# Will this change to a Trainium2 kernel pass its check?

The kernel runs 3 model parts in a row (ditxl, bertb, codegen350) on the 8 cores of one Trainium2 chip. It is written with Tile and Bass and kept as a source tree under src/, which a build step joins into one file. The check builds it, runs it in the instruction-level simulator with the race detector on, and compares the outputs with a reference. The source before the change passes.

## The change

~~~diff
--- a/src/bertb/config.py
+++ b/src/bertb/config.py
@@ -8,6 +8,6 @@
     return rank if rank < 6 else rank - 6
 B_V, B_O, G_A, B_A, B_DOWN, G_M, B_M, B_Q, B_K = 0, 6, 12, 18, 24, 30, 36, 42, 44
 C_GA, C_BA, C_UP, C_DOWN, ROWS = 46, 54, 62, 66, 74
-BROWS, WQKV, WO = 17, 19, 22
-WUP, WDN = (23, 24, 25, 26), (27, 28, 29, 33)
+BROWS, WQKV, WO = 20, 22, 25
+WUP, WDN = (26, 27, 28, 29), (30, 31, 32, 36)
 
--- a/src/bertb/load.py
+++ b/src/bertb/load.py
@@ -3,7 +3,7 @@
 ROW_DMAS = 11
 def rows(k):
     t, act = k.t, k.act
-    act.wait_ge(k.s.su_pool, 8)
+    act.wait_ge(k.s.su_pool, 9)
     for at, name, n in (
         (c.B_V, "bertb_b_v", 6), (c.B_O, "bertb_b_o", 6), (c.G_A, "bertb_g_a", 6), (c.B_A, "bertb_b_a", 6), (c.B_DOWN, "bertb_b_down", 6),
         (c.G_M, "bertb_g_m", 6), (c.B_M, "bertb_b_m", 6), (c.C_GA, "codegen350_g_a", 8), (c.C_BA, "codegen350_b_a", 8),
@@ -17,7 +17,7 @@
         at = slice(128 * c.pair(rank), 128 * c.pair(rank) + 128)
         small = [(t.b_rows[i : i + 2, :64], g("b_" + n)[at].rearrange("(h e) -> h e", e=64)) for i, n in ((c.B_Q, "q"), (c.B_K, "k"))]
         return small + [(t.b_wqkv[:, i], g("w_" + n)[:, at].rearrange("(k p) n -> p k n", p=128)) for i, n in enumerate("qkv")]
-    k.sp.wait_ge(k.s.su_pool, 8)
+    k.sp.wait_ge(k.s.su_pool, 9)
     issue_by_rank(k, c.BROWS, 5, mine)
     issue(k, c.WO, [(t.b_wo[:], g("w_o").rearrange("(k p) n -> p k n", p=128))])
 def cut(k, i):
--- a/src/codegen350/config.py
+++ b/src/codegen350/config.py
@@ -5,5 +5,5 @@
 EPS = 1e-5
 PIECE = 24
 GROUP = 8
-KEYS, WO, WQKV, VALUES, WUP, WDN = (32, 34, 30, 31), 35, 36, (39, 40, 41, 42), 43, 44
+KEYS, WO, WQKV, VALUES, WUP, WDN = (35, 37, 33, 34), 38, 39, (42, 43, 44, 45), 46, 47
 
--- a/src/common/sems.py
+++ b/src/common/sems.py
@@ -1,6 +1,6 @@
 from src.common.stream import NAMES as STREAM
 DITXL = (
-    "rows_m rows_d co_pe co_dve md_pe md_act md_dve md_h md_ha x_m1 x_m2 sd_pe sd_dve sd_act x_st ln_nm ln_ev ln_evd ln_tp qk_pe qk_act qk_dve own_pe own_dve "
+    "rows_m rows_1 rows_d co_pe co_dve md_pe md_act md_dve md_h md_ha x_m1 x_m2 sd_pe sd_dve sd_act x_st ln_nm ln_ev ln_evd ln_tp qk_pe qk_act qk_dve own_pe own_dve "
     "x_mix0 x_mix1 op_pe op_dve op_act x_h2_00 x_h2_01 x_h2_02 x_h2_10 x_h2_11 x_h2_12 up_pe up_act dn_pe dn_dve "
     "x_ff_00 x_ff_01 x_ff_02 x_ff_10 x_ff_11 x_ff_12 rd_pe rd_dve "
     "ro_pe ro_act x_y0_0 x_y0_1"
--- a/src/common/setup.py
+++ b/src/common/setup.py
@@ -1,15 +1,16 @@
 from src.common.kernel import ALU
 def constants(k):
     t, pool, s = k.t, k.pool, k.s
+    pool.memset(t.d_cond[:], 0.0).then_inc(s.su_pool, 1)
     pool.memset(t.d_rows[:], 0.0).then_inc(s.su_pool, 1)
     pool.memset(t.ident[:], 0.0).then_inc(s.su_pool, 1)
-    pool.wait_ge(s.su_pool, 2)
+    pool.wait_ge(s.su_pool, 3)
     pool.affine_select(out=t.ident[:], in_=t.ident[:], pattern=[[-1, 128]], compare_op=ALU.not_equal, fill=1.0, base=0, channel_multiplier=1).then_inc(s.su_pool, 1)
-    pool.wait_ge(s.su_pool, 3)
+    pool.wait_ge(s.su_pool, 4)
     pool.tensor_copy(t.ident_f[:], t.ident[:]).then_inc(s.su_pool, 1)
     pool.memset(t.ones[:], 1.0).then_inc(s.su_pool, 1)
     pool.memset(t.eps6[:], 1e-6).then_inc(s.su_pool, 1)
     pool.memset(t.eps5[:], 1e-5).then_inc(s.su_pool, 1)
     pool.memset(t.b_rows[:], 0.0).then_inc(s.su_pool, 1)
-IDENT = 3
+IDENT = 4
 
--- a/src/ditxl/columns.py
+++ b/src/ditxl/columns.py
@@ -11,7 +11,7 @@
 def second_biases(k):
     t, s = k.t, k.s
     k.dve.wait_ge(s.co_dve, 1)
-    k.dve.tensor_copy(t.d_bm[:], t.d_cols[:, 18:54]).then_inc(s.co_dve, 1)
+    k.dve.tensor_copy(t.d_bm[:], t.d_cols[:, 0:36]).then_inc(s.co_dve, 1)
     k.dve.wait_ge(s.co_dve, 2)
-    k.dve.tensor_scalar(t.d_bm[:, 18:27], t.d_cols[:, 36:45], 1.0, None, ALU.add).then_inc(s.co_dve, 1)
+    k.dve.tensor_scalar(t.d_bm[:, 18:27], t.d_cols[:, 18:27], 1.0, None, ALU.add).then_inc(s.co_dve, 1)
 
--- a/src/ditxl/config.py
+++ b/src/ditxl/config.py
@@ -10,6 +10,6 @@
 PIECES = 3
 AUG = 96
 M1, M2 = 18, 36
-B_MOD, B_O, B_DOWN, B_V, B_UP, B_Q, B_K, ROWS = 0, 54, 63, 72, 81, 86, 88, 90
-XO, WM1, X, WQ, WK, WV, WM2, WO, WUP, WDN, LOADS = 0, 1, 2, 8, 9, 10, 11, 12, 14, 15, 17
+B_MOD, B_O, B_DOWN, B_V, B_UP, B_Q, B_K, ROWS = 0, 36, 45, 54, 63, 68, 70, 72
+XO, WM1, X, WQ, WK, WV, WM2, WO, WUP, WDN, LOADS = 0, 2, 4, 10, 11, 12, 13, 15, 17, 18, 20
 
--- a/src/ditxl/ln1.py
+++ b/src/ditxl/ln1.py
@@ -16,10 +16,10 @@
     if j >= 3:
         pe.wait_ge(s.ln_ev, j - 2)
         pe.wait_ge(s.ln_evd, j - 2)
-    slot = k.bank(2 * (j % 3), 2, BF)
+    slot, xh = k.bank(2 * (j % 3), 2, BF), t.d_xh[:, j % 3, :].rearrange("n (p f) -> n p f", f=c.KC)
     for f in range(c.KC):
         at = 128 * f if f < 5 else 1024 + 128 * (f - 5)
-        last = pe.transpose(slot[:, at : at + 128], t.d_xh[:, j % 3, 128 * f : 128 * f + 128], t.ident[:])
+        last = pe.transpose(slot[:, at : at + 128], xh[:, :, f], t.ident[:])
     last.then_inc(s.ln_tp, 1)
 def empty(k, j):
     t, s, act, dve = k.t, k.s, k.act, k.dve
--- a/src/ditxl/load.py
+++ b/src/ditxl/load.py
@@ -2,11 +2,14 @@
 from src.ditxl import config as c
 def rows(k):
     t, act, g = k.t, k.act, lambda n: k.ins["ditxl_" + n]
-    act.dma_start(t.d_cond[:], g("cond").rearrange("a (k p) -> (a k) p", p=72)).then_inc(k.s.rows_m, 16)
     act.wait_ge(k.s.su_pool, 1)
+    act.dma_start(t.d_cond[0:1, :], g("cond")[:, 0:128]).then_inc(k.s.rows_m, 16)
+    act.dma_start(t.d_cond[1:2, :16], g("cond")[:, 128:144]).then_inc(k.s.rows_m, 16)
+    act.dma_start(t.d_bm1[:], g("b_mod")[0 : 2 * c.D].rearrange("(m p k) -> p m k", m=2, k=c.KC)).then_inc(k.s.rows_1, 16)
+    act.wait_ge(k.s.su_pool, 2)
     r = t.d_rows
     whole = lambda at, v, n: act.dma_start(r[at : at + n, :], v.rearrange("(n p) -> n p", p=128)).then_inc(k.s.rows_d, 16)
-    whole(c.B_MOD, g("b_mod"), 54)
+    whole(c.B_MOD, g("b_mod")[2 * c.D :], 36)
     for i, n in ((c.B_Q, "q"), (c.B_K, "k")):
         act.dma_start(r[i : i + 2, : c.E], g("b_" + n).rearrange("(h e) -> h e", e=c.E)).then_inc(k.s.rows_d, 16)
     whole(c.B_V, g("b_v"), 9)
@@ -15,18 +18,21 @@
     whole(c.B_UP, g("b_up")[0:512], 4)
     act.dma_start(r[c.B_UP + 4 : c.B_UP + 5, :64], g("b_up")[512:576].rearrange("(n p) -> n p", p=64)).then_inc(k.s.rows_d, 16)
 ROW_DMAS = 8
-def loads(k):
+def first(k):
+    t, g = k.t, lambda n: k.ins["ditxl_" + n]
+    x, xr = g("x").rearrange("(p j) d -> p j d", j=c.NT), g("x").rearrange("(h r l) d -> r h l d", h=2, r=8)
+    wm, one = g("w_mod"), 128 * c.M1
+    issue_by_rank(k, c.XO, 2, lambda r: [(t.d_xo[c.L * h : c.L * (h + 1), :], xr[r, h]) for h in range(2)])
+    issue(k, c.WM1, [(t.d_wm1[:], wm[0:128, :one]), (t.d_wm1b[:], wm[128:144, :one])])
+    issue(k, c.X, [(t.d_x[:, j, :], x[:, j, :]) for j in range(c.NT)])
+    issue(k, c.WQ, [(t.d_wqkv[:, i], g("w_" + n).rearrange("(p k) n -> p k n", k=c.KC)) for i, n in enumerate("qkv")])
+def second(k):
     t, g = k.t, lambda n: k.ins["ditxl_" + n]
     kp = lambda w: w.rearrange("(k p) n -> p k n", p=128)
-    x, xr = g("x").rearrange("(p j) d -> p j d", j=c.NT), g("x").rearrange("(h r l) d -> r h l d", h=2, r=8)
-    wm = g("w_mod").rearrange("(k p) n -> p k n", p=72)
-    one = 128 * c.M1
-    issue_by_rank(k, c.XO, 1, lambda r: [(t.d_xo[:], xr[r])])
-    issue(k, c.WM1, [(t.d_wm1[:], wm[:, :, :one])] + [(t.d_x[:, j, :], x[:, j, :]) for j in range(c.NT)])
-    issue(k, c.WQ, [(t.d_wqkv[:, :, i, :], kp(g("w_" + n))) for i, n in enumerate("qkv")])
+    wm, one = g("w_mod"), 128 * c.M1
     k.sp.wait_ge(k.s.md_h, 6)
     k.sp.wait_ge(k.s.md_ha, 3)
-    issue(k, c.WM2, [(t.d_wm2[:], wm[:, :, one:])])
+    issue(k, c.WM2, [(t.d_wm2[:], wm[0:128, one:]), (t.d_wm2b[:], wm[128:144, one:])])
     wo, wdn = kp(g("w_o")), g("w_down")
     issue(k, c.WO, [(t.d_wo[:, :5, :], wo[:, :5, :]), (t.d_wo[:, 5:, :], wo[:, 5:, :]), (t.d_wup[:], kp(g("w_up"))),
                     (t.d_wdn[:, :4, :], kp(wdn[0:512, :])), (t.d_wdn[:64, 4, :], wdn[512:576, :])])
--- a/src/ditxl/mod.py
+++ b/src/ditxl/mod.py
@@ -6,8 +6,8 @@
 def silu(k, bank):
     t, s = k.t, k.s
     k.pe.wait_ge(s.su_pool, IDENT)
-    k.pe.wait_ge(s.rows_m, 16)
-    ps = k.bank(bank, dt=BF)[:72, :2]
+    k.pe.wait_ge(s.rows_m, 32)
+    ps = k.bank(bank, dt=BF)[:, :2]
     k.pe.transpose(ps, t.d_cond[:], t.ident[:2, :2]).then_inc(s.md_pe, 1)
     k.dve.wait_ge(s.md_pe, 1)
     k.dve.tensor_copy(t.d_cc[:], ps).then_inc(s.md_dve, 1)
@@ -18,14 +18,15 @@
     k.dve.wait_ge(s.md_dve, 2)
     k.dve.wait_ge(s.md_act, 1)
     k.dve.scalar_tensor_tensor(t.d_silu[:], t.d_th[:], 1.0, t.d_half[:], ALU.add, ALU.mult).then_inc(s.md_dve, 1)
-def partial(k, bank, w, load, n, mine, rows, every, sem, pe_at, dve_at):
+def partial(k, bank, block, load, n, mine, rows, every, sem, pe_at, dve_at):
     t, s, pe, dve = k.t, k.s, k.pe, k.dve
-    pe.wait_ge(k.ring[load % RING], 16 * (load // RING + 1))
+    for i in (load, load + 1):
+        pe.wait_ge(k.ring[i % RING], 16 * (i // RING + 1))
     pe.wait_ge(s.md_dve, 3)
     ps = k.bank(bank)
     for b in range(n):
-        for j in range(2):
-            last = pe.matmul(ps[:, b : b + 1], w[:, j, 128 * b : 128 * b + 128], t.d_silu[:, j : j + 1], start=j == 0, stop=j == 1)
+        for j, w in enumerate(block(b)):
+            last = pe.matmul(ps[:, b : b + 1], w, t.d_silu[: w.shape[0], j : j + 1], start=j == 0, stop=j == 1)
     last.then_inc(s.md_pe, 1)
     dve.wait_ge(s.md_pe, pe_at + 1)
     dve.tensor_copy(mine[:], ps[:, :n]).then_inc(s.md_dve, 1)
@@ -45,15 +46,16 @@
     last.then_inc(s.md_pe, 1)
 def first(k, bank):
     t = k.t
-    partial(k, bank, t.d_wm1, c.WM1, c.M1, t.d_m1, t.d_m1r, t.d_m1a, k.s.x_m1, 1, 3)
+    block = lambda b: [w[:, c.D * (b // 9) : c.D * (b // 9 + 1)].rearrange("q (p j) -> q p j", j=c.KC)[:, :, b % 9] for w in (t.d_wm1, t.d_wm1b)]
+    partial(k, bank, block, c.WM1, c.M1, t.d_m1, t.d_m1r, t.d_m1a, k.s.x_m1, 1, 3)
 def first_total(k, bank):
     t, s, dve = k.t, k.s, k.dve
     total(k, bank, c.M1, t.d_m1a, s.x_m1, 3)
     ps = k.bank(bank)
     dve.wait_ge(s.md_pe, 4)
-    dve.wait_ge(s.co_dve, 1)
-    dve.tensor_add(t.d_sh1[:], ps[:, 0:9], t.d_cols[:, 0:9]).then_inc(s.md_dve, 1)
-    dve.scalar_tensor_tensor(t.d_sc1[:], ps[:, 9:18], 1.0, t.d_cols[:, 9:18], ALU.add, ALU.add).then_inc(s.md_dve, 1)
+    dve.wait_ge(s.rows_1, 16)
+    dve.tensor_add(t.d_sh1[:], ps[:, 0:9], t.d_bm1[:, 0, :]).then_inc(s.md_dve, 1)
+    dve.scalar_tensor_tensor(t.d_sc1[:], ps[:, 9:18], 1.0, t.d_bm1[:, 1, :], ALU.add, ALU.add).then_inc(s.md_dve, 1)
 def apply_first(k):
     t, s, dve, act = k.t, k.s, k.dve, k.act
     dve.wait_ge(s.md_dve, 7)
@@ -70,12 +72,13 @@
             dve.tensor_scalar(t.d_hT[:, j, :], t.d_xT[:, j, :], sc, sh, ALU.mult, ALU.add).then_inc(s.md_h, 1)
 def second(k, bank):
     t = k.t
-    partial(k, bank, t.d_wm2, c.WM2, c.M2, t.d_m2, t.d_m2r, t.d_m2a, k.s.x_m2, 4, 7)
+    partial(k, bank, lambda b: [w[:, 128 * b : 128 * b + 128] for w in (t.d_wm2, t.d_wm2b)], c.WM2, c.M2, t.d_m2, t.d_m2r, t.d_m2a, k.s.x_m2, 4, 7)
 def second_total(k, bank):
     t, s, dve = k.t, k.s, k.dve
     total(k, bank, c.M2, t.d_m2a, s.x_m2, 7)
     b = t.d_cols
     dve.wait_ge(s.md_pe, 7)
+    dve.wait_ge(s.co_dve, 3)
     dve.tensor_add(t.d_mod[:].rearrange("p m f -> p (m f)"), k.bank(bank)[:, : c.M2], t.d_bm[:]).then_inc(s.md_dve, 1)
     dve.wait_ge(s.md_dve, 10)
     dve.tensor_mul(t.d_mbo[:], t.d_mod[:, 0, :], b[:, c.B_O : c.B_O + 9]).then_inc(s.md_dve, 1)
--- a/src/ditxl/plan.py
+++ b/src/ditxl/plan.py
@@ -7,8 +7,8 @@
     return run(
         at,
         ("d_rows", [ROWS, 128], BF, "load", "ln1"), ("d_cols", [128, ROWS], F32, "ln1", "nout"), ("d_bm", [128, M2], F32, "ln1", "attn"),
-        ("d_cond", [2, 72], BF, "load", "ln1"), ("d_cc", [72, 2], F32, "ln1", "ln1"), ("d_th", [72, 2], F32, "ln1", "ln1"),
-        ("d_half", [72, 2], F32, "ln1", "ln1"), ("d_silu", [72, 2], BF, "ln1", "attn"),
+        ("d_bm1", [128, 2, KC], BF, "load", "ln1"), ("d_cond", [2, 128], BF, "load", "ln1"), ("d_cc", [128, 2], F32, "ln1", "ln1"),
+        ("d_th", [128, 2], F32, "ln1", "ln1"), ("d_half", [128, 2], F32, "ln1", "ln1"), ("d_silu", [128, 2], BF, "ln1", "attn"),
         ("d_m1", [128, M1], F32, "ln1", "ln1"), ("d_m1r", [M1, 128], F32, "ln1", "ln1"),
         ("d_sh1", col, F32, "ln1", "qkv"), ("d_sc1", col, F32, "ln1", "qkv"),
         ("d_m2", [128, M2], F32, "qkv", "attn"), ("d_m2r", [M2, 128], F32, "qkv", "attn"),
@@ -20,11 +20,11 @@
 def early(at):
     x, at = run(at, ("d_x", [128, NT, D], BF, "load", "ln1"), ("d_xh", [128, 3, D], BF, "ln1", "ln1"))
     p, _ = run(x[0][3], ("d_pT", [128, 2, NT, T], BF, "attn", "attn"))
-    xt, at = run(at, ("d_xT", [128, KC, T], BF, "ln1", "ln1"), ("d_wm1", [72, 2, 128 * M1], BF, "load", "ln1"))
-    w, _ = run(xt[0][3], ("d_wm2", [72, 2, 128 * M2], BF, "qkv", "attn"))
+    xt, at = run(at, ("d_xT", [128, KC, T], BF, "ln1", "ln1"), ("d_wm1", [128, 128 * M1], BF, "load", "ln1"), ("d_wm1b", [16, 128 * M1], BF, "load", "ln1"))
+    w, _ = run(xt[0][3], ("d_wm2", [128, 128 * M2], BF, "qkv", "attn"), ("d_wm2b", [16, 128 * M2], BF, "qkv", "attn"))
     rest, at = run(
         at,
-        ("d_hT", [128, KC, T], BF, "ln1", "qkv"), ("d_wqkv", [128, KC, 3, 144], BF, "load", "qkv"),
+        ("d_hT", [128, KC, T], BF, "ln1", "qkv"), ("d_wqkv", [128, 3, KC, 144], BF, "load", "qkv"),
         *((f"d_{n}T{h}", [128, T], BF, "load", "attn") for n in "qk" for h in range(2)), ("d_vA", [128, NT, 2, E + 1], BF, "load", "attn"),
     )
     return x + p + xt + w + rest, at
--- a/src/ditxl/qkv.py
+++ b/src/ditxl/qkv.py
@@ -21,7 +21,7 @@
     for j in range(c.KC):
         if (i, h) == (0, 0):
             pe.wait_ge((s.md_h, s.md_h, s.md_ha)[j % 3], (2 * (j // 3) + 1, 2 * (j // 3) + 2, j // 3 + 1)[j % 3])
-        w = t.d_wqkv[:, j, i, c.E * h : c.E * h + c.E]
+        w = t.d_wqkv[:, i, j, c.E * h : c.E * h + c.E]
         for a, n in ((0, 512), (512, 256)):
             last = pe.matmul(ps[: c.E, a : a + n], w, t.d_hT[:, j, a : a + n], start=j == 0, stop=j == c.KC - 1)
     last.then_inc(s.qk_pe, 1)
@@ -34,7 +34,7 @@
     for i in range(3):
         for j in range(c.KC):
             n = 128 * (3 * u + i)
-            last = pe.matmul(ps[:, 144 * i : 144 * i + 144], t.d_hT[:, j, n : n + 128], t.d_wqkv[:, j, 2, :], start=j == 0, stop=j == c.KC - 1)
+            last = pe.matmul(ps[:, 144 * i : 144 * i + 144], t.d_hT[:, j, n : n + 128], t.d_wqkv[:, 2, j, :], start=j == 0, stop=j == c.KC - 1)
     last.then_inc(s.qk_pe, 1)
 def empty_q(k, h):
     t, s, act = k.t, k.s, k.act
--- a/src/ditxl/stats.py
+++ b/src/ditxl/stats.py
@@ -5,7 +5,8 @@
 from src.ditxl import config as c
 def own(k, bank):
     t, s, pe, dve = k.t, k.s, k.pe, k.dve
-    dve.wait_ge(k.ring[c.XO % RING], 16 * (c.XO // RING + 1))
+    for i in (c.XO, c.XO + 1):
+        dve.wait_ge(k.ring[i % RING], 16 * (i // RING + 1))
     for b in range(3):
         last = dve.bn_stats(t.d_st[:, b, :], t.d_xo[:, 384 * b : 384 * b + 384])
     last.then_inc(s.sd_dve, 1)
--- a/src/stream_order.py
+++ b/src/stream_order.py
@@ -4,19 +4,19 @@
 from src.ditxl import load as d
 def stream(k):
     s, wait = k.s, k.sp.wait_ge
-    d.loads(k)
+    d.first(k)
+    d.second(k)
     b.first(k)
-    b.up(k, 0), b.up(k, 1)
+    b.up(k, 0)
     wait(s.x_mix0, RECV)
     wait(s.at_pv, 2)
-    b.up(k, 2)
+    b.up(k, 1), b.up(k, 2)
     wait(s.x_h2_02, RECV)
     b.up(k, 3), b.down(k, 0)
     wait(s.x_hand1, RECV)
     wait(s.op_pe, 10)
-    b.down(k, 1), b.down(k, 2)
+    b.down(k, 1), b.down(k, 2), g.keys(k, 2), g.keys(k, 3), g.keys(k, 0)
     wait(s.x_bmix, RECV)
-    g.keys(k, 2), g.keys(k, 3), g.keys(k, 0)
     wait(s.up_pe, 10)
     wait(s.dn_pe, 18)
     b.down(k, 3)
~~~

## Review

The change moves stream load numbers, the set-up counter, the modulation tiles and the order of loads. Which files make up src/?

~~~text
$ wc -l src/*
    1 src/NAME
   12 src/bertb/config.py
   57 src/bertb/ff.py
   17 src/bertb/heads.py
   31 src/bertb/load.py
   40 src/bertb/oproj.py
   15 src/bertb/out.py
   32 src/bertb/plan.py
   69 src/bertb/qkv.py
  206 src/build.py
    8 src/codegen350/config.py
   58 src/codegen350/ff.py
   29 src/codegen350/keys.py
   21 src/codegen350/load.py
   38 src/codegen350/plan.py
   55 src/codegen350/qkv.py
   42 src/codegen350/rot.py
   75 src/codegen350/scores.py
   27 src/common/arena.py
  106 src/common/attn.py
   30 src/common/exchange.py
   18 src/common/kernel.py
   53 src/common/norm_t.py
   14 src/common/sems.py
   14 src/common/setup.py
   14 src/common/stream.py
   16 src/ditxl/columns.py
   14 src/ditxl/config.py
   50 src/ditxl/down.py
   26 src/ditxl/heads.py
   31 src/ditxl/ln1.py
   32 src/ditxl/load.py
   82 src/ditxl/mod.py
   53 src/ditxl/oproj.py
   17 src/ditxl/out.py
   13 src/ditxl/own.py
   52 src/ditxl/plan.py
   57 src/ditxl/qkv.py
   37 src/ditxl/stats.py
   24 src/ditxl/up.py
   27 src/main.py
   39 src/plan.py
  106 src/schedule.py
   31 src/stream_order.py
 1789 total
~~~

The listing showed src/ditxl/plan.py with 52 lines, which the change edits. How are the ditxl tiles laid out in memory and for which phases?

~~~text
$ cat -n src/ditxl/plan.py | sed -n '1,52p'
1	from concourse import mybir
2	from src.common.arena import run
3	from src.ditxl.config import D, E, KC, L, M1, M2, NT, ROWS, T
4	BF, F32 = mybir.dt.bfloat16, mybir.dt.float32
5	def columns(at):
6	    col = [128, KC]
7	    return run(
8	        at,
9	        ("d_rows", [ROWS, 128], BF, "load", "ln1"), ("d_cols", [128, ROWS], F32, "ln1", "nout"), ("d_bm", [128, M2], F32, "ln1", "attn"),
10	        ("d_cond", [2, 72], BF, "load", "ln1"), ("d_cc", [72, 2], F32, "ln1", "ln1"), ("d_th", [72, 2], F32, "ln1", "ln1"),
11	        ("d_half", [72, 2], F32, "ln1", "ln1"), ("d_silu", [72, 2], BF, "ln1", "attn"),
12	        ("d_m1", [128, M1], F32, "ln1", "ln1"), ("d_m1r", [M1, 128], F32, "ln1", "ln1"),
13	        ("d_sh1", col, F32, "ln1", "qkv"), ("d_sc1", col, F32, "ln1", "qkv"),
14	        ("d_m2", [128, M2], F32, "qkv", "attn"), ("d_m2r", [M2, 128], F32, "qkv", "attn"),
15	        ("d_mod", [128, 4, KC], F32, "attn", "nout"), ("d_mbo", col, F32, "attn", "oproj"), ("d_mbd", col, F32, "attn", "nout"),
16	        ("d_st", [2 * L, 3, 6], F32, "ln1", "ln1"), ("d_mv", [2 * L, 2], F32, "ln1", "ln1"), ("d_sr", [2, 2 * L], F32, "ln1", "ln1"),
17	        ("d_sra", [2, 2, 8, L], F32, "load", "ln1"), ("d_mc", [128, NT, 2], F32, "ln1", "ln1"), ("d_rs", [128, NT], F32, "ln1", "ln1"),
18	        ("d_nmax", [128, 2 * NT], BF, "attn", "attn"), ("d_rec", [128, NT, 1], F32, "attn", "attn"),
19	    )
20	def early(at):
21	    x, at = run(at, ("d_x", [128, NT, D], BF, "load", "ln1"), ("d_xh", [128, 3, D], BF, "ln1", "ln1"))
22	    p, _ = run(x[0][3], ("d_pT", [128, 2, NT, T], BF, "attn", "attn"))
23	    xt, at = run(at, ("d_xT", [128, KC, T], BF, "ln1", "ln1"), ("d_wm1", [72, 2, 128 * M1], BF, "load", "ln1"))
24	    w, _ = run(xt[0][3], ("d_wm2", [72, 2, 128 * M2], BF, "qkv", "attn"))
25	    rest, at = run(
26	        at,
27	        ("d_hT", [128, KC, T], BF, "ln1", "qkv"), ("d_wqkv", [128, KC, 3, 144], BF, "load", "qkv"),
28	        *((f"d_{n}T{h}", [128, T], BF, "load", "attn") for n in "qk" for h in range(2)), ("d_vA", [128, NT, 2, E + 1], BF, "load", "attn"),
29	    )
30	    return x + p + xt + w + rest, at
31	def middle(at):
32	    return run(at, ("d_wo", [128, KC, D], BF, "load", "oproj"), ("d_wup", [128, KC, 576], BF, "load", "battn"), ("d_wdn", [128, 5, D], BF, "load", "nout"))
33	def rows(at):
34	    ch, f = [128, 2, KC, L], "oproj"
35	    first, mid = run(
36	        at,
37	        ("d_mix", [128, NT, 144], BF, "attn", "attn"), ("d_mr", [L, 2, 8, 144], BF, "load", f), ("d_xo", [2 * L, D], BF, "load", f),
38	        ("d_xb", ch, F32, "attn", f), ("d_mT", ch, BF, f, f), ("d_rb", ch, BF, f, f), ("d_c", ch, BF, f, f),
39	        ("d_sq", ch, BF, f, f), ("d_rstd", [128, 2, L], F32, f, f), ("d_t", ch, BF, f, f),
40	    )
41	    blocks, _ = run(mid, ("d_m1a", [M1, 8, 128], F32, "load", "ln1"), ("d_m2a", [M2, 8, 128], F32, "load", "attn"))
42	    last, end = run(
43	        mid,
44	        ("d_h2", ch, BF, f, "upn"), ("d_out", [L, 2, D], BF, "upn", "nout"), ("d_r", ch, F32, f, "nout"), ("d_y", ch, BF, "dnc", "boproj"),
45	    )
46	    return first + blocks + last, end
47	def ff(at):
48	    return run(
49	        at,
50	        ("d_h2a", [128, 2, 8, KC, L], BF, "oproj", "battn"), ("d_hid", [128, 5, 384], BF, "upc", "dnn"),
51	        ("d_part", [128, 8, KC, L], BF, "dnc", "nout"), ("d_pr", [128, 2, 8, KC, L], BF, "oproj", "nout"),
52	    )
~~~

The listing showed src/plan.py with 39 lines. How are the three models' tiles placed against each other?

~~~text
$ cat -n src/plan.py | sed -n '1,39p'
1	from concourse import mybir
2	from src.common.arena import BASE, END, run
3	from src.bertb import plan as b
4	from src.codegen350 import plan as c
5	from src.ditxl import plan as d
6	BF, F32 = mybir.dt.bfloat16, mybir.dt.float32
7	f, z = "load", "cout"
8	CONST, at = run(
9	    0,
10	    ("ident", [128, 128], BF, f, z), ("ones", [128, 128], BF, f, z), ("ident_f", [128, 128], F32, f, z), ("eps6", [128, 1], F32, f, z), ("eps5", [128, 1], F32, f, z),
11	)
12	D_COLS, at = d.columns(at)
13	B_COLS, at = b.columns(at)
14	C_CONSTS, EARLY_AT = c.consts(at)
15	EARLY, MIDDLE_AT = d.early(EARLY_AT)
16	D_FF, b_ff_at = d.ff(EARLY_AT)
17	B_FF, k0_at = b.ff(b_ff_at)
18	K0, k0_end = c.key(k0_at, 0, "oproj")
19	C_VALUES, values_end = c.values(EARLY_AT)
20	C_WEIGHTS, weights_end = c.weights(b_ff_at)
21	MIDDLE, ROWS_AT = d.middle(MIDDLE_AT)
22	ff_at = MIDDLE_AT + 20736
23	B_OVER_WO, over_wo_end = b.over_wo(MIDDLE_AT)
24	B_OVER_FF, k1_at = b.over_ff(ff_at)
25	K1, wo_at = c.key(k1_at, 1, "boproj")
26	C_WO, wo_end = c.wo(wo_at)
27	ROWS, FIRST_AT = d.rows(ROWS_AT)
28	B_ACTS, acts_end = b.acts(ROWS_AT)
29	B_FIRST, k2_at = b.first(FIRST_AT)
30	C_ACTS, c_acts_end = c.acts(FIRST_AT + 13824)
31	K2, k3_at = c.key(k2_at, 2, "oproj")
32	K3, end = c.key(k3_at, 3, "oproj")
33	PLAN = CONST + D_COLS + B_COLS + C_CONSTS + EARLY + D_FF + B_FF + C_VALUES + C_WEIGHTS + MIDDLE + B_OVER_WO + B_OVER_FF
34	PLAN += C_WO + ROWS + B_ACTS + B_FIRST + C_ACTS + K0 + K1 + K2 + K3
35	SLAB = END - BASE
36	FREE = SLAB - end
37	assert values_end <= b_ff_at and k0_end <= MIDDLE_AT and weights_end <= k0_at and over_wo_end <= ff_at and wo_end <= ROWS_AT
38	assert c_acts_end <= k2_at and acts_end <= FIRST_AT, (c_acts_end - k2_at, acts_end - FIRST_AT)
39	assert FREE >= 0, FREE
~~~

The listing showed src/ditxl/mod.py with 82 lines, which the change edits heavily. Which counts and engines does the modulation use?

~~~text
$ cat -n src/ditxl/mod.py | sed -n '1,80p'
1	from src.common import exchange
2	from src.common.kernel import ACT, ALU, BF
3	from src.common.setup import IDENT
4	from src.common.stream import RING
5	from src.ditxl import config as c
6	def silu(k, bank):
7	    t, s = k.t, k.s
8	    k.pe.wait_ge(s.su_pool, IDENT)
9	    k.pe.wait_ge(s.rows_m, 16)
10	    ps = k.bank(bank, dt=BF)[:72, :2]
11	    k.pe.transpose(ps, t.d_cond[:], t.ident[:2, :2]).then_inc(s.md_pe, 1)
12	    k.dve.wait_ge(s.md_pe, 1)
13	    k.dve.tensor_copy(t.d_cc[:], ps).then_inc(s.md_dve, 1)
14	    k.act.wait_ge(s.md_dve, 1)
15	    k.act.activation(t.d_th[:], t.d_cc[:], ACT.Tanh, scale=0.5).then_inc(s.md_act, 1)
16	    k.dve.wait_ge(s.md_dve, 1)
17	    k.dve.tensor_scalar(t.d_half[:], t.d_cc[:], 0.5, None, ALU.mult).then_inc(s.md_dve, 1)
18	    k.dve.wait_ge(s.md_dve, 2)
19	    k.dve.wait_ge(s.md_act, 1)
20	    k.dve.scalar_tensor_tensor(t.d_silu[:], t.d_th[:], 1.0, t.d_half[:], ALU.add, ALU.mult).then_inc(s.md_dve, 1)
21	def partial(k, bank, w, load, n, mine, rows, every, sem, pe_at, dve_at):
22	    t, s, pe, dve = k.t, k.s, k.pe, k.dve
23	    pe.wait_ge(k.ring[load % RING], 16 * (load // RING + 1))
24	    pe.wait_ge(s.md_dve, 3)
25	    ps = k.bank(bank)
26	    for b in range(n):
27	        for j in range(2):
28	            last = pe.matmul(ps[:, b : b + 1], w[:, j, 128 * b : 128 * b + 128], t.d_silu[:, j : j + 1], start=j == 0, stop=j == 1)
29	    last.then_inc(s.md_pe, 1)
30	    dve.wait_ge(s.md_pe, pe_at + 1)
31	    dve.tensor_copy(mine[:], ps[:, :n]).then_inc(s.md_dve, 1)
32	    pe.wait_ge(s.md_dve, dve_at + 1)
33	    pe.wait_ge(s.su_pool, IDENT + 1)
34	    pe.matmul(ps[:n, :128], mine[:], t.ident_f[:], start=True, stop=True).then_inc(s.md_pe, 1)
35	    dve.wait_ge(s.md_pe, pe_at + 2)
36	    dve.tensor_copy(rows[:], ps[:n, :128]).then_inc(s.md_dve, 1)
37	    k.pool.wait_ge(s.md_dve, dve_at + 2)
38	    exchange.gather(k, every[:], rows[:], sem, "R b f -> S b R f")
39	def total(k, bank, n, every, sem, dve_at):
40	    t, s, pe = k.t, k.s, k.pe
41	    pe.wait_ge(sem, exchange.RECV)
42	    pe.wait_ge(s.md_dve, dve_at + 2)
43	    for r in range(8):
44	        last = pe.matmul(k.bank(bank)[:, :n], every[:, r, :], t.ident_f[:n, :n], start=r == 0, stop=r == 7)
45	    last.then_inc(s.md_pe, 1)
46	def first(k, bank):
47	    t = k.t
48	    partial(k, bank, t.d_wm1, c.WM1, c.M1, t.d_m1, t.d_m1r, t.d_m1a, k.s.x_m1, 1, 3)
49	def first_total(k, bank):
50	    t, s, dve = k.t, k.s, k.dve
51	    total(k, bank, c.M1, t.d_m1a, s.x_m1, 3)
52	    ps = k.bank(bank)
53	    dve.wait_ge(s.md_pe, 4)
54	    dve.wait_ge(s.co_dve, 1)
55	    dve.tensor_add(t.d_sh1[:], ps[:, 0:9], t.d_cols[:, 0:9]).then_inc(s.md_dve, 1)
56	    dve.scalar_tensor_tensor(t.d_sc1[:], ps[:, 9:18], 1.0, t.d_cols[:, 9:18], ALU.add, ALU.add).then_inc(s.md_dve, 1)
57	def apply_first(k):
58	    t, s, dve, act = k.t, k.s, k.dve, k.act
59	    dve.wait_ge(s.md_dve, 7)
60	    dve.wait_ge(s.ln_ev, c.NT)
61	    dve.wait_ge(s.ln_evd, c.NT)
62	    act.wait_ge(s.md_dve, 7)
63	    act.wait_ge(s.ln_ev, c.NT)
64	    act.wait_ge(s.ln_evd, c.NT)
65	    for j in range(c.KC):
66	        sc, sh = t.d_sc1[:, j : j + 1], t.d_sh1[:, j : j + 1]
67	        if j % 3 == 2:
68	            act.activation(t.d_hT[:, j, :], t.d_xT[:, j, :], ACT.Identity, bias=sh, scale=sc).then_inc(s.md_ha, 1)
69	        else:
70	            dve.tensor_scalar(t.d_hT[:, j, :], t.d_xT[:, j, :], sc, sh, ALU.mult, ALU.add).then_inc(s.md_h, 1)
71	def second(k, bank):
72	    t = k.t
73	    partial(k, bank, t.d_wm2, c.WM2, c.M2, t.d_m2, t.d_m2r, t.d_m2a, k.s.x_m2, 4, 7)
74	def second_total(k, bank):
75	    t, s, dve = k.t, k.s, k.dve
76	    total(k, bank, c.M2, t.d_m2a, s.x_m2, 7)
77	    b = t.d_cols
78	    dve.wait_ge(s.md_pe, 7)
79	    dve.tensor_add(t.d_mod[:].rearrange("p m f -> p (m f)"), k.bank(bank)[:, : c.M2], t.d_bm[:]).then_inc(s.md_dve, 1)
80	    dve.wait_ge(s.md_dve, 10)
~~~

Open hazards: shifted su_pool counts, ring numbers, second XO and WM loads, d_cols columns, d_cond padding, feature order in d_hT, arena growth, keys loaded before x_bmix, b.up(1) loaded later. Who waits on su_pool and on the ring?

~~~text
$ grep -rnE 'su_pool|ring\[|IDENT|c\.(XO|X|WM1|WM2|WQ|WK|WV|WO|WUP|WDN|LOADS)\b|LOADS|co_dve|rows_m|rows_d' src
src/ditxl/down.py:11:            for i in (c.WDN, c.WDN + 1):
src/ditxl/down.py:12:                pe.wait_ge(k.ring[i % RING], 16 * (i // RING + 1))
src/ditxl/stats.py:3:from src.common.setup import IDENT
src/ditxl/stats.py:8:    dve.wait_ge(k.ring[c.XO % RING], 16 * (c.XO // RING + 1))
src/ditxl/stats.py:15:    pe.wait_ge(s.su_pool, IDENT + 1)
src/ditxl/stats.py:33:    act.wait_ge(s.su_pool, IDENT + 3)
src/ditxl/config.py:14:XO, WM1, X, WQ, WK, WV, WM2, WO, WUP, WDN, LOADS = 0, 1, 2, 8, 9, 10, 11, 12, 14, 15, 17
src/ditxl/columns.py:6:    k.pe.wait_ge(s.rows_d, 16 * ROW_DMAS)
src/ditxl/columns.py:10:    k.dve.tensor_copy(t.d_cols[:], ps).then_inc(s.co_dve, 1)
src/ditxl/columns.py:13:    k.dve.wait_ge(s.co_dve, 1)
src/ditxl/columns.py:14:    k.dve.tensor_copy(t.d_bm[:], t.d_cols[:, 18:54]).then_inc(s.co_dve, 1)
src/ditxl/columns.py:15:    k.dve.wait_ge(s.co_dve, 2)
src/ditxl/columns.py:16:    k.dve.tensor_scalar(t.d_bm[:, 18:27], t.d_cols[:, 36:45], 1.0, None, ALU.add).then_inc(s.co_dve, 1)
src/ditxl/mod.py:3:from src.common.setup import IDENT
src/ditxl/mod.py:8:    k.pe.wait_ge(s.su_pool, IDENT)
src/ditxl/mod.py:9:    k.pe.wait_ge(s.rows_m, 16)
src/ditxl/mod.py:23:    pe.wait_ge(k.ring[load % RING], 16 * (load // RING + 1))
src/ditxl/mod.py:33:    pe.wait_ge(s.su_pool, IDENT + 1)
src/ditxl/mod.py:48:    partial(k, bank, t.d_wm1, c.WM1, c.M1, t.d_m1, t.d_m1r, t.d_m1a, k.s.x_m1, 1, 3)
src/ditxl/mod.py:54:    dve.wait_ge(s.co_dve, 1)
src/ditxl/mod.py:73:    partial(k, bank, t.d_wm2, c.WM2, c.M2, t.d_m2, t.d_m2r, t.d_m2a, k.s.x_m2, 4, 7)
src/ditxl/up.py:9:        pe.wait_ge(k.ring[c.WUP % RING], 16 * (c.WUP // RING + 1))
src/ditxl/load.py:5:    act.dma_start(t.d_cond[:], g("cond").rearrange("a (k p) -> (a k) p", p=72)).then_inc(k.s.rows_m, 16)
src/ditxl/load.py:6:    act.wait_ge(k.s.su_pool, 1)
src/ditxl/load.py:8:    whole = lambda at, v, n: act.dma_start(r[at : at + n, :], v.rearrange("(n p) -> n p", p=128)).then_inc(k.s.rows_d, 16)
src/ditxl/load.py:11:        act.dma_start(r[i : i + 2, : c.E], g("b_" + n).rearrange("(h e) -> h e", e=c.E)).then_inc(k.s.rows_d, 16)
src/ditxl/load.py:16:    act.dma_start(r[c.B_UP + 4 : c.B_UP + 5, :64], g("b_up")[512:576].rearrange("(n p) -> n p", p=64)).then_inc(k.s.rows_d, 16)
src/ditxl/load.py:24:    issue_by_rank(k, c.XO, 1, lambda r: [(t.d_xo[:], xr[r])])
src/ditxl/load.py:25:    issue(k, c.WM1, [(t.d_wm1[:], wm[:, :, :one])] + [(t.d_x[:, j, :], x[:, j, :]) for j in range(c.NT)])
src/ditxl/load.py:26:    issue(k, c.WQ, [(t.d_wqkv[:, :, i, :], kp(g("w_" + n))) for i, n in enumerate("qkv")])
src/ditxl/load.py:29:    issue(k, c.WM2, [(t.d_wm2[:], wm[:, :, one:])])
src/ditxl/load.py:31:    issue(k, c.WO, [(t.d_wo[:, :5, :], wo[:, :5, :]), (t.d_wo[:, 5:, :], wo[:, 5:, :]), (t.d_wup[:], kp(g("w_up"))),
src/ditxl/qkv.py:18:    load = c.WQ + i
src/ditxl/qkv.py:19:    pe.wait_ge(k.ring[load % RING], 16 * (load // RING + 1))
src/ditxl/qkv.py:31:        pe.wait_ge(k.ring[c.WV % RING], 16 * (c.WV // RING + 1))
src/ditxl/ln1.py:6:    i = c.X + j
src/ditxl/ln1.py:7:    dve.wait_ge(k.ring[i % RING], 16 * (i // RING + 1))
src/ditxl/oproj.py:29:        for i in (c.WO, c.WO + 1):
src/ditxl/oproj.py:30:            pe.wait_ge(k.ring[i % RING], 16 * (i // RING + 1))
src/common/stream.py:6:            k.sp.wait_ge(k.ring[i % RING], 16 * (i // RING))
(76 lines in all)
~~~

src/ditxl/plan.py lines 9 to 37 give the old shapes of these tiles; the readers of those tiles outside src/ditxl/mod.py were not all shown. Which lines of src/ read d_cols, d_bm, d_hT, d_xT, d_xh, d_xo, d_wqkv or the modulation tiles?

~~~text
$ grep -rnE 'd_cols|d_bm|d_hT|d_xT|d_xh|d_xo|d_wqkv|d_wm|d_cond|d_silu|d_rows|d_sh1|d_sc1|B_MOD' src
src/ditxl/stats.py:10:        last = dve.bn_stats(t.d_st[:, b, :], t.d_xo[:, 384 * b : 384 * b + 384])
src/ditxl/config.py:13:B_MOD, B_O, B_DOWN, B_V, B_UP, B_Q, B_K, ROWS = 0, 54, 63, 72, 81, 86, 88, 90
src/ditxl/plan.py:9:        ("d_rows", [ROWS, 128], BF, "load", "ln1"), ("d_cols", [128, ROWS], F32, "ln1", "nout"), ("d_bm", [128, M2], F32, "ln1", "attn"),
src/ditxl/plan.py:10:        ("d_cond", [2, 72], BF, "load", "ln1"), ("d_cc", [72, 2], F32, "ln1", "ln1"), ("d_th", [72, 2], F32, "ln1", "ln1"),
src/ditxl/plan.py:11:        ("d_half", [72, 2], F32, "ln1", "ln1"), ("d_silu", [72, 2], BF, "ln1", "attn"),
src/ditxl/plan.py:13:        ("d_sh1", col, F32, "ln1", "qkv"), ("d_sc1", col, F32, "ln1", "qkv"),
src/ditxl/plan.py:21:    x, at = run(at, ("d_x", [128, NT, D], BF, "load", "ln1"), ("d_xh", [128, 3, D], BF, "ln1", "ln1"))
src/ditxl/plan.py:23:    xt, at = run(at, ("d_xT", [128, KC, T], BF, "ln1", "ln1"), ("d_wm1", [72, 2, 128 * M1], BF, "load", "ln1"))
src/ditxl/plan.py:24:    w, _ = run(xt[0][3], ("d_wm2", [72, 2, 128 * M2], BF, "qkv", "attn"))
src/ditxl/plan.py:27:        ("d_hT", [128, KC, T], BF, "ln1", "qkv"), ("d_wqkv", [128, KC, 3, 144], BF, "load", "qkv"),
src/ditxl/plan.py:37:        ("d_mix", [128, NT, 144], BF, "attn", "attn"), ("d_mr", [L, 2, 8, 144], BF, "load", f), ("d_xo", [2 * L, D], BF, "load", f),
src/ditxl/columns.py:8:    k.pe.transpose(ps, t.d_rows[:], t.ident[: c.ROWS, : c.ROWS]).then_inc(s.co_pe, 1)
src/ditxl/columns.py:10:    k.dve.tensor_copy(t.d_cols[:], ps).then_inc(s.co_dve, 1)
src/ditxl/columns.py:14:    k.dve.tensor_copy(t.d_bm[:], t.d_cols[:, 18:54]).then_inc(s.co_dve, 1)
src/ditxl/columns.py:16:    k.dve.tensor_scalar(t.d_bm[:, 18:27], t.d_cols[:, 36:45], 1.0, None, ALU.add).then_inc(s.co_dve, 1)
src/ditxl/mod.py:11:    k.pe.transpose(ps, t.d_cond[:], t.ident[:2, :2]).then_inc(s.md_pe, 1)
src/ditxl/mod.py:20:    k.dve.scalar_tensor_tensor(t.d_silu[:], t.d_th[:], 1.0, t.d_half[:], ALU.add, ALU.mult).then_inc(s.md_dve, 1)
src/ditxl/mod.py:28:            last = pe.matmul(ps[:, b : b + 1], w[:, j, 128 * b : 128 * b + 128], t.d_silu[:, j : j + 1], start=j == 0, stop=j == 1)
src/ditxl/mod.py:48:    partial(k, bank, t.d_wm1, c.WM1, c.M1, t.d_m1, t.d_m1r, t.d_m1a, k.s.x_m1, 1, 3)
src/ditxl/mod.py:55:    dve.tensor_add(t.d_sh1[:], ps[:, 0:9], t.d_cols[:, 0:9]).then_inc(s.md_dve, 1)
src/ditxl/mod.py:56:    dve.scalar_tensor_tensor(t.d_sc1[:], ps[:, 9:18], 1.0, t.d_cols[:, 9:18], ALU.add, ALU.add).then_inc(s.md_dve, 1)
src/ditxl/mod.py:66:        sc, sh = t.d_sc1[:, j : j + 1], t.d_sh1[:, j : j + 1]
src/ditxl/mod.py:68:            act.activation(t.d_hT[:, j, :], t.d_xT[:, j, :], ACT.Identity, bias=sh, scale=sc).then_inc(s.md_ha, 1)
src/ditxl/mod.py:70:            dve.tensor_scalar(t.d_hT[:, j, :], t.d_xT[:, j, :], sc, sh, ALU.mult, ALU.add).then_inc(s.md_h, 1)
src/ditxl/mod.py:73:    partial(k, bank, t.d_wm2, c.WM2, c.M2, t.d_m2, t.d_m2r, t.d_m2a, k.s.x_m2, 4, 7)
src/ditxl/mod.py:77:    b = t.d_cols
src/ditxl/mod.py:79:    dve.tensor_add(t.d_mod[:].rearrange("p m f -> p (m f)"), k.bank(bank)[:, : c.M2], t.d_bm[:]).then_inc(s.md_dve, 1)
src/ditxl/own.py:8:        last = pe.transpose(ps[:, f].rearrange("p h l -> p (h l)"), t.d_xo[:, 128 * f : 128 * f + 128], t.ident[: 2 * c.L, : 2 * c.L])
src/ditxl/up.py:24:        act.activation(t.d_hid[:n, m, :], k.bank(BANKS[m])[:n, :384], ACT.Gelu_apprx_tanh, bias=t.d_cols[:n, c.B_UP + m : c.B_UP + m + 1]).then_inc(s.up_act, 1)
src/ditxl/load.py:5:    act.dma_start(t.d_cond[:], g("cond").rearrange("a (k p) -> (a k) p", p=72)).then_inc(k.s.rows_m, 16)
src/ditxl/load.py:7:    r = t.d_rows
src/ditxl/load.py:9:    whole(c.B_MOD, g("b_mod"), 54)
src/ditxl/load.py:24:    issue_by_rank(k, c.XO, 1, lambda r: [(t.d_xo[:], xr[r])])
src/ditxl/load.py:25:    issue(k, c.WM1, [(t.d_wm1[:], wm[:, :, :one])] + [(t.d_x[:, j, :], x[:, j, :]) for j in range(c.NT)])
src/ditxl/load.py:26:    issue(k, c.WQ, [(t.d_wqkv[:, :, i, :], kp(g("w_" + n))) for i, n in enumerate("qkv")])
src/ditxl/load.py:29:    issue(k, c.WM2, [(t.d_wm2[:], wm[:, :, one:])])
src/ditxl/qkv.py:24:        w = t.d_wqkv[:, j, i, c.E * h : c.E * h + c.E]
src/ditxl/qkv.py:26:            last = pe.matmul(ps[: c.E, a : a + n], w, t.d_hT[:, j, a : a + n], start=j == 0, stop=j == c.KC - 1)
src/ditxl/qkv.py:37:            last = pe.matmul(ps[:, 144 * i : 144 * i + 144], t.d_hT[:, j, n : n + 128], t.d_wqkv[:, j, 2, :], start=j == 0, stop=j == c.KC - 1)
src/ditxl/qkv.py:45:    act.activation(out, k.bank(QK_BANK[0, h], 2)[: c.E, : c.T], ACT.Identity, bias=t.d_cols[: c.E, c.B_Q + h : c.B_Q + h + 1]).then_inc(s.qk_act, 1)
(46 lines in all)
~~~

src/plan.py asserts FREE is not negative and places tiles with run. How does src/common/arena.py size and align a tile, and where does the slab end?

~~~text
$ cat -n src/common/arena.py | sed -n '1,27p'
1	from types import SimpleNamespace
2	from concourse import mybir
3	BASE, END = 16512, 229344
4	BANK = 512
5	BANKS = 8
6	PHASES = ["load", "ln1", "qkv", "attn", "oproj", "upc", "dnc", "upn", "bqkv", "battn", "dnn", "nout", "boproj", "bup", "bdn", "bout", "cqkv", "cattn", "cout"]
7	SIZE = {mybir.dt.bfloat16: 2, mybir.dt.float32: 4}
8	def nbytes(shape, dtype):
9	    n = SIZE[dtype]
10	    for d in shape[1:]:
11	        n *= d
12	    return -(-n // 32) * 32
13	def run(at, *entries):
14	    plan = []
15	    for name, shape, dtype, first, last in entries:
16	        plan.append((name, shape, dtype, at, first, last))
17	        at += nbytes(shape, dtype)
18	    return plan, at
19	def check(plan):
20	    rows = [(n, o, o + nbytes(s, d), PHASES.index(a), PHASES.index(z)) for n, s, d, o, a, z in plan]
21	    for i, (n, o, e, a, z) in enumerate(rows):
22	        assert BASE + e <= END and a <= z, (n, e)
23	        for m, p, f, b, y in rows[:i]:
24	            assert e <= p or f <= o or z < b or y < a, f"{n} and {m} share bytes in one phase"
25	def place_all(nc, plan):
26	    check(plan)
27	    return SimpleNamespace(**{n: nc.alloc_sbuf_tensor_at(n, list(s), d, offset=BASE + o) for n, s, d, o, _, _ in plan})
~~~

stats.py line 33 waits on IDENT + 3, and arena.py rounds each tile up to 32 bytes. The list of waits was cut at 40 of 76 lines; src/ditxl was covered by it. Which ring and su_pool waits stand in src/bertb, and with which numbers?

~~~text
$ grep -rnE 'su_pool|IDENT|ring\[|BROWS|WQKV|WUP|WDN|c\.WO' src/bertb
src/bertb/ff.py:16:                n = c.WUP[m // 6]
src/bertb/ff.py:18:                pe.wait_ge(k.ring[n % RING], 16 * (n // RING + 1))
src/bertb/ff.py:37:            n = c.WDN[n]
src/bertb/ff.py:38:            pe.wait_ge(k.ring[n % RING], 16 * (n // RING + 1))
src/bertb/config.py:11:BROWS, WQKV, WO = 17, 19, 22
src/bertb/config.py:12:WUP, WDN = (23, 24, 25, 26), (27, 28, 29, 33)
src/bertb/load.py:6:    act.wait_ge(k.s.su_pool, 8)
src/bertb/load.py:20:    k.sp.wait_ge(k.s.su_pool, 8)
src/bertb/load.py:21:    issue_by_rank(k, c.BROWS, 5, mine)
src/bertb/load.py:22:    issue(k, c.WO, [(t.b_wo[:], g("w_o").rearrange("(k p) n -> p k n", p=128))])
src/bertb/load.py:29:    issue(k, c.WUP[i], [cut(k, i)[0]])
src/bertb/load.py:31:    issue(k, c.WDN[i], [cut(k, i)[1]])
src/bertb/qkv.py:10:    for i in (c.BROWS, c.BROWS + 1):
src/bertb/qkv.py:11:        pe.wait_ge(k.ring[i % RING], 16 * (i // RING + 1))
src/bertb/qkv.py:33:        w = c.WQKV + i
src/bertb/qkv.py:34:        pe.wait_ge(k.ring[w % RING], 16 * (w // RING + 1))
src/bertb/oproj.py:25:    pe.wait_ge(k.ring[c.WO % RING], 16 * (c.WO // RING + 1))
~~~

Which ring and su_pool waits stand in src/codegen350, and does a literal count there need the shift by one?

~~~text
$ grep -rnE 'su_pool|IDENT|ring|issue|KEYS|WQKV|VALUES|WUP|WDN|c\.WO' src/codegen350
src/codegen350/ff.py:8:    pe.wait_ge(k.ring[c.WUP % RING], 16 * (c.WUP // RING + 1))
src/codegen350/ff.py:22:    for n in (c.WO, c.WDN):
src/codegen350/ff.py:23:        pe.wait_ge(k.ring[n % RING], 16 * (n // RING + 1))
src/codegen350/config.py:8:KEYS, WO, WQKV, VALUES, WUP, WDN = (32, 34, 30, 31), 35, 36, (39, 40, 41, 42), 43, 44
src/codegen350/scores.py:57:            n = c.VALUES[b // c.PIECE]
src/codegen350/scores.py:58:            pe.wait_ge(k.ring[n % RING], 16 * (n // RING + 1))
src/codegen350/load.py:1:from src.common.stream import issue
src/codegen350/load.py:9:    issue(k, load, [(tile[:].rearrange("s b h e -> s (b h) e"), src.rearrange("b h s e -> s (b h) e"))])
src/codegen350/load.py:11:    piece(k, "k_past", i, (k.t.c_k0, k.t.c_k1, k.t.c_k2, k.t.c_k3)[i], c.KEYS[i])
src/codegen350/load.py:13:    piece(k, "v_past", i, (k.t.c_v0, k.t.c_v1, k.t.c_v2, k.t.c_v3)[i], c.VALUES[i])
src/codegen350/load.py:16:    issue(k, c.WQKV, [(k.t.c_wqkv[:, i], w(n)) for i, n in enumerate("qkv")])
src/codegen350/load.py:18:    issue(k, c.WO, [(k.t.c_wo[:], k.ins["codegen350_w_o"][:, :])])
src/codegen350/load.py:21:    issue(k, c.WUP, [(k.t.c_wup[:], w("w_up")), (k.t.c_wdn[:], w("w_down"))])
src/codegen350/qkv.py:30:        w = c.WQKV + i
src/codegen350/qkv.py:31:        pe.wait_ge(k.ring[w % RING], 16 * (w // RING + 1))
src/codegen350/keys.py:16:        n = c.KEYS[first // c.PIECE]
src/codegen350/keys.py:17:        pe.wait_ge(k.ring[n % RING], 16 * (n // RING + 1))
~~~

The ring waits of bertb and codegen350 use configured names, the two su_pool waits of bertb a literal 8 that becomes 9, and loads 20 to 47 shift by three alike; setup.py's count becomes nine. The change loads g.keys before x_bmix and b.up(1) later. src/plan.py places bertb tiles with b.columns, b.ff, b.over_wo, b.over_ff, b.acts and b.first. What are their shapes and spans?

~~~text
$ cat -n src/bertb/plan.py | sed -n '1,32p'
1	from concourse import mybir
2	from src.common.arena import run
3	from src.bertb.config import D, E, FF, HC, KC, L, NT, ROWS, T
4	BF, F32 = mybir.dt.bfloat16, mybir.dt.float32
5	def columns(at):
6	    return run(at, ("b_rows", [ROWS, 128], BF, "load", "qkv"), ("b_cols", [128, ROWS], F32, "qkv", "cout"), ("b_up", [HC, 128], BF, "load", "bup"))
7	UP, DN = [128, KC, 768], [128, 6, D]
8	def first(at):
9	    return run(
10	        at,
11	        ("b_wqkv", [128, 3, KC, 128], BF, "load", "bqkv"), ("b_wo", [128, KC, D], BF, "load", "boproj"), ("b_pT", [128, 2, NT, T], BF, "battn", "battn"),
12	        ("b_wup0", UP, BF, "load", "bup"), ("b_wup1", UP, BF, "load", "bup"),
13	    )
14	def ff(at):
15	    return run(at, ("b_wup2", UP, BF, "oproj", "bup"), ("b_wup3", UP, BF, "oproj", "bup"), ("b_wdn0", DN, BF, "oproj", "bdn"))
16	def over_wo(at):
17	    return run(at, ("b_wdn1", DN, BF, "upc", "bdn"), ("b_wdn2", DN, BF, "upc", "bdn"), ("b_out", [L, D], BF, "bout", "bout"))
18	def over_ff(at):
19	    return run(at, ("b_wdn3", DN, BF, "boproj", "bdn"), ("b_hid", [128, HC, L], BF, "bup", "bdn"), ("b_x1b", [128, KC, L], F32, "boproj", "bdn"))
20	def acts(at):
21	    ch = [128, KC, L]
22	    return run(
23	        at,
24	        ("b_xa", [128, 8, KC, L], BF, "upc", "bqkv"),
25	        *((f"b_{n}{h}", [128, T], BF, "upc", "battn") for n in ("qT", "kT") for h in range(2)),
26	        ("b_vT", [128, T], BF, "bqkv", "bqkv"), ("b_vA", [128, NT, 2, E + 1], BF, "upc", "battn"),
27	        ("b_nmax", [128, 2 * NT], BF, "battn", "battn"), ("b_rec", [128, NT, 1], F32, "battn", "battn"),
28	        ("b_mix", [128, NT, 128], BF, "battn", "battn"), ("b_mr", [L, 8, 128], BF, "upc", "boproj"), ("b_mT", ch, BF, "boproj", "boproj"),
29	        ("b_xb", ch, F32, "bqkv", "boproj"), ("b_r", ch, F32, "boproj", "bdn"), ("b_rb", ch, BF, "boproj", "bdn"), ("b_c", ch, BF, "boproj", "bdn"),
30	        ("b_sq", ch, BF, "boproj", "bdn"), ("b_rstd", [128, L], F32, "boproj", "bdn"), ("b_t", ch, BF, "boproj", "bdn"),
31	        ("b_x1", ch, BF, "boproj", "bdn"), ("b_y", ch, BF, "bdn", "bout"),
32	    )
~~~

src/plan.py places K0, K1, K2 and K3 and the asserts depend on them. What are the codegen350 tile shapes and spans?

~~~text
$ cat -n src/codegen350/plan.py | sed -n '1,38p'
1	from concourse import mybir
2	from src.common.arena import run
3	from src.codegen350.config import B, D, E, KC, PIECE, XC
4	BF, F32 = mybir.dt.bfloat16, mybir.dt.float32
5	CACHE = [128, PIECE, 2, E]
6	def consts(at):
7	    f, z = "load", "cout"
8	    return run(
9	        at,
10	        ("c_rot", [128, 128], BF, f, z), ("c_swap", [128, 64, 2], BF, f, z), ("c_row", [1, 2, 128], F32, f, z), ("c_cs", [1, 2, 16], BF, f, z),
11	        ("c_one", [1, 1], F32, f, z), ("c_csc", [128, 2], F32, f, z), ("c_hones", [128, 128], BF, f, z), ("c_hrow", [1, 2, 128], BF, f, z),
12	        ("c_first", [128, 1], F32, f, z), ("c_fr", [1, B], BF, f, z), ("c_bdn", [1, D], BF, f, z),
13	    )
14	def key(at, i, first):
15	    return run(at, (f"c_k{i}", CACHE, BF, first, "cattn"))
16	def values(at):
17	    return run(
18	        at,
19	        ("c_ya", [128, 8, XC, 48], BF, "boproj", "cqkv"), *((f"c_v{i}", CACHE, BF, "boproj", "cattn") for i in range(4)),
20	        ("c_wqkv", [128, 3, KC, 128], BF, "boproj", "cqkv"),
21	    )
22	def wo(at):
23	    return run(at, ("c_wo", [128, D], BF, "boproj", "cout"))
24	def weights(at):
25	    return run(at, ("c_wup", [128, KC, 512], BF, "bdn", "cattn"), ("c_wdn", [128, 4, D], BF, "bdn", "cout"))
26	def acts(at):
27	    f, x, h = "bdn", [128, XC, B], [128, B]
28	    return run(
29	        at,
30	        ("c_x", x, BF, "bout", "cout"), ("c_c", x, BF, "cqkv", "cqkv"), ("c_sq", x, BF, "cqkv", "cqkv"), ("c_rstd", h, F32, "cqkv", "cqkv"),
31	        ("c_t", x, BF, "cqkv", "cqkv"), ("c_hT", [128, KC, B], BF, "cqkv", "cattn"),
32	        ("c_q", h, BF, "cqkv", "cattn"), ("c_k", h, BF, "cqkv", "cattn"), ("c_v", h, BF, "cqkv", "cattn"), ("c_qbd", [128, B, 2], BF, f, "cattn"),
33	        ("c_z", h, BF, "cqkv", "cattn"), ("c_sb", [128, 2, B], BF, "cattn", "cattn"), ("c_nm", [B, 2], F32, "cattn", "cattn"),
34	        ("c_nmax", [B, 2], BF, "cattn", "cattn"), ("c_mrow", [1, 2, B], BF, "cattn", "cattn"), ("c_p", [128, 2, B], BF, "cattn", "cattn"),
35	        ("c_ps", h, F32, "cattn", "cattn"), ("c_dd", h, F32, "cattn", "cattn"), ("c_u", h, F32, "cattn", "cattn"), ("c_mix", h, BF, "cattn", "cout"),
36	        ("c_hid", [128, 4, B], BF, "cattn", "cout"), ("c_xm", x, BF, "cqkv", "cout"), ("c_part", [B, D], BF, "cout", "cout"),
37	        ("c_pr", [B, 8, 128], BF, "cqkv", "cout"), ("c_blk", [B, 128], BF, "cout", "cout"), ("c_y", [B, 8, 128], BF, "cqkv", "cout"),
38	    )
~~~

src/plan.py's asserts need numbers from the bertb and codegen350 config files. What are T, NT, L, B, XC and HC there?

~~~text
$ grep -rnE '^(D|T|E|KC|NT|L|B|XC|HC|FF|HID|RANKS|.*, B)\b.*=' src
src/ditxl/config.py:1:D, T, E, FF = 1152, 768, 72, 4608
src/ditxl/config.py:2:KC = 9
src/ditxl/config.py:3:NT = 6
src/ditxl/config.py:6:HID = 576
src/ditxl/config.py:8:L = 48
src/bertb/config.py:1:D, T, E, FF = 768, 384, 64, 3072
src/bertb/config.py:2:KC, NT, L = 6, 3, 48
src/bertb/config.py:6:HC = 24
src/codegen350/ff.py:5:HID, SHARE, SUM = 3, (4, 5), 6
src/codegen350/config.py:1:D, B, E = 1024, 96, 64
src/codegen350/config.py:2:KC, XC = 8, 6
~~~

The lines of src/ditxl/columns.py were not shown whole; grep printed lines 6, 8, 10 and 13 to 16, so its PSUM waits stay open and unedited. Operand limits for stride 9 stay open too, and the code behind op_pe 10 was not listed. Does the changed kernel pass the check?

## Verdict

1. The change reorders ditxl features to 9p+k, splits XO and the modulation weights into two loads each, adds d_bm1, and moves b.up(1) later and three key loads earlier.
2. Feature order: turn, w_q/w_k/w_v, the first modulation block and d_bm1 use 9p+k together; d_hT is read in qkv.py lines 26 and 37. The second modulation keeps 128-blocks.
3. Set-up counts: with the d_cond memset, setup.py's count becomes nine. IDENT 4, stats.py's IDENT+3 and both waits for 9 follow.
4. Ring: loads from BROWS on shift by three; both XO and both WM loads are waited for.
5. Memory: new d_bm1 and wider d_cond, less the smaller d_cols, add 64+96-96=64 bytes. By the plans' sizes FREE stays likely near 1900. d_wm2 plus d_wm2b take 18432 of the 23040 bytes of d_xT, d_wm1 and d_wm1b, behind md_h 6 and md_ha 3.
6. Biases: DVE still waits co_dve 1 in columns.py line 13, so act inherits d_cols through md_dve 7; second_total now waits co_dve 3.
7. Weightiest: keys before x_bmix. K2 and K3 lie past B_FIRST; K0 covers part of d_qT0, then d_qT1, d_kT0, d_kT1 and the start of d_vA, read before op_pe 10, which is still waited for. stream_order.py gains no wait line.
8. Open: stride-9 tensor-engine operands and columns.py's PSUM waits; both weigh little.

Forecast: passes.

## The check

~~~text
tile_stack_ditxl_bertb_codegen350.py: 42 modules, 1637 lines
Relative error of output 0 in the simulator: 2.426e-03
Relative error of output 1 in the simulator: 5.659e-03
Relative error of output 2 in the simulator: 7.353e-03
1 passed
~~~

## What the pass rests on

The kernel passed, with relative errors up to 7.353e-03. The columns.py lines stay partly unread. first_total now rests on rows_1 alone for d_bm1, while rows_d loads follow on the same queue. Do the docs say whether loads of one queue complete in order?

~~~text
$ grep -rnE '(same|one) (DMA )?queue|[Rr]ace detector|complete (in|out of) order|FIFO' docs
(library or docs, not printed)
~~~

columns.py was not shown whole before: which waits stand in it, and do they tie the vector engine to the row loads?

~~~text
$ cat -n src/ditxl/columns.py | sed -n '1,17p'
1	from src.common.kernel import ALU, BF
2	from src.ditxl import config as c
3	from src.ditxl.load import ROW_DMAS
4	def columns(k, bank):
5	    t, s = k.t, k.s
6	    k.pe.wait_ge(s.rows_d, 16 * ROW_DMAS)
7	    ps = k.bank(bank, dt=BF)[:, : c.ROWS]
8	    k.pe.transpose(ps, t.d_rows[:], t.ident[: c.ROWS, : c.ROWS]).then_inc(s.co_pe, 1)
9	    k.dve.wait_ge(s.co_pe, 1)
10	    k.dve.tensor_copy(t.d_cols[:], ps).then_inc(s.co_dve, 1)
11	def second_biases(k):
12	    t, s = k.t, k.s
13	    k.dve.wait_ge(s.co_dve, 1)
14	    k.dve.tensor_copy(t.d_bm[:], t.d_cols[:, 0:36]).then_inc(s.co_dve, 1)
15	    k.dve.wait_ge(s.co_dve, 2)
16	    k.dve.tensor_scalar(t.d_bm[:, 18:27], t.d_cols[:, 18:27], 1.0, None, ALU.add).then_inc(s.co_dve, 1)
~~~

docs/trainium-docs/engines/05-dma-engines.md line 425 says that nothing orders DMAs across the 16 engines, and the rows_d loads, of at most 36 rows, use fewer of them than the 128-partition load of d_bm1, so the rows_d wait of columns.py line 6 does not cover d_bm1. Does removing the rows_1 wait make the check fail, and under which name?

The rows_1 wait in first_total of src/ditxl/mod.py holds the vector engine until the load that the act queue issues into d_bm1 has landed. It replaces the old co_dve wait, which covered the same biases in d_cols. Without it, the two additions into d_sh1 and d_sc1 read d_bm1 with no order after its write: the later rows_d loads, awaited in columns.py line 6, do not show that this load's writes have landed. The race detector should report a RaceCondition between that load and the vector read.

~~~diff
--- a/src/ditxl/mod.py
+++ b/src/ditxl/mod.py
@@ -53,7 +53,6 @@
     total(k, bank, c.M1, t.d_m1a, s.x_m1, 3)
     ps = k.bank(bank)
     dve.wait_ge(s.md_pe, 4)
-    dve.wait_ge(s.rows_1, 16)
     dve.tensor_add(t.d_sh1[:], ps[:, 0:9], t.d_bm1[:, 0, :]).then_inc(s.md_dve, 1)
     dve.scalar_tensor_tensor(t.d_sc1[:], ps[:, 9:18], 1.0, t.d_bm1[:, 1, :], ALU.add, ALU.add).then_inc(s.md_dve, 1)
 def apply_first(k):
~~~

The check should fail with a data race, a RaceCondition on d_bm1 between the DMA write of the act queue and the vector engine's tensor_add in first_total; likely no deadlock and no build refusal.

~~~text
tile_stack_ditxl_bertb_codegen350.py: 42 modules, 1636 lines
E   concourse.bass_interp.WorkerRaceCondition: Worker process crashed during simulation: 2 (exit code 1), 8 (exit code 1)
E   Worker 2 raised bass_rust.RaceCondition: Single-core race (core 1)
E   READ(timed_kernel/d_bm1_102) without proper synchronization with prior op WRITE(timed_kernel/d_bm1_102) that updates rows_1 to 16, but this READ only waited on rows_1 >= 0. The prior op is SDMA packets on HWDGE queue of Activation (qActDynamicHW) engines 0,1,2,3,4,5,6,7,8,9,10,11,12,13,14,15 (#2 on engine 0).
E   Prior Instruction I-1528 : ACT DMACopy out=[dt.bfloat16@timed_kernel/d_bm1_102_set:[[18, 128], [9, 2], [1, 9]]] in=[dt.bfloat16@ditxl_b_mod_set:[[9, 128], [1152, 2], [1, 9]]] queue=qActDynamicHW mode=Copy oob_is_err=True cce_op=AluOpType.bypass single_packet=False ant_dge_precooked=True  update:S[rows_1]+=16 layer=timed_kernel
E   Current Instruction I-1708 : DVE TensorTensor wait:S[md_pe]>=4 out=[dt.float32@timed_kernel/d_sh1_110_set:[[9, 128], [1, 9]]] in=[dt.float32@banks_set+3584:[[4096, 128], [1, 9]], dt.bfloat16@timed_kernel/d_bm1_102_set:[[18, 128], [1, 9]]] op=AluOpType.add  update:S[md_dve]++1 layer=timed_kernel
E   Prior WRITE AP: PhysicalAccessPattern(ap=[[18, 128], [9, 2], [1, 9]], offset=0, dtype=dt.bfloat16, dynamic_ap_info=None, memref='timed_kernel/d_bm1_102', memsetref='timed_kernel/d_bm1_102_set', shape_register=None, bass_ap=None)
E   Current READ AP: PhysicalAccessPattern(ap=[[18, 128], [1, 9]], offset=0, dtype=dt.bfloat16, dynamic_ap_info=None, memref='timed_kernel/d_bm1_102', memsetref='timed_kernel/d_bm1_102_set', shape_register=None, bass_ap=None)
E   Shadow view of prior WRITE:16
E   Shadow view of current READ:252
E   Prior Instruction Traceback:
E     File "test_sim_stack_ditxl_bertb_codegen350.py", line 1161, in test_tile_stack_ditxl_bertb_codegen350
E       _rtest()
E     File "test_sim_stack_ditxl_bertb_codegen350.py", line 867, in test_tile_stack_ditxl_bertb_codegen350
E       _ret = tile_stack_ditxl_bertb_codegen350_kernel(tc, ins, outs)
E     File "src/main.py:27, in tile_stack_ditxl_bertb_codegen350_kernel
E       schedule__program(k)
E     File "src/schedule.py:94, in schedule__program
E       schedule__start(k)
E     File "src/schedule.py:19, in schedule__start
E       ditxl_load__rows(k)
E     File "src/ditxl/load.py:8, in ditxl_load__rows
E       act.dma_start(t.d_bm1[:], g("b_mod")[0 : 2 * ditxl_config__D].rearrange("(m p k) -> p m k", m=2, k=ditxl_config__KC)).then_inc(k.s.rows_1, 16)
E   Current Instruction Traceback:
E     File "test_sim_stack_ditxl_bertb_codegen350.py", line 1161, in test_tile_stack_ditxl_bertb_codegen350
E       _rtest()
E     File "test_sim_stack_ditxl_bertb_codegen350.py", line 867, in test_tile_stack_ditxl_bertb_codegen350
E       _ret = tile_stack_ditxl_bertb_codegen350_kernel(tc, ins, outs)
E     File "src/main.py:27, in tile_stack_ditxl_bertb_codegen350_kernel
E       schedule__program(k)
E     File "src/schedule.py:94, in schedule__program
E       schedule__start(k)
E     File "src/schedule.py:35, in schedule__start
E       ditxl_mod__first_total(k, 7)
E     File "src/ditxl/mod.py:56, in ditxl_mod__first_total
E       dve.tensor_add(t.d_sh1[:], ps[:, 0:9], t.d_bm1[:, 0, :]).then_inc(s.md_dve, 1)
E   caused by RuntimeError: in instruction I-1708: OpDebugInfo(OpDebugInfoData { op_name: None, tensorizer_id: None, filename: Some("tile_stack_ditxl_bertb_codegen350.py"), lineno: Some(1206), bass_funcname: Some("ditxl_mod__first_total"), kernel_name: Some("test_tile_stack_ditxl_bertb_codegen350:timed_kernel"), 
E   (The other workers' errors are in this exception's `raised`, and on stderr.)
1 failed
~~~

## Why

The changed kernel passed, as forecast. In src/ditxl/mod.py, first_total now adds biases from d_bm1, which the act queue loads in src/ditxl/load.py with an increment of 16 on rows_1; the vector engine waits for rows_1 to reach 16 before both additions. With that wait removed, the check failed with a RaceCondition on d_bm1 between the load's write and the read of the tensor_add. The runs do not isolate the other parts, such as the feature order, the ring numbers, the su_pool counts or the keys loaded before x_bmix. In both versions that passed, first_total waits on a semaphore tied to the biases it adds, co_dve for d_cols before the change and rows_1 for d_bm1 after it; without the rows_1 wait the changed kernel failed.

Read before the verdict: src/ditxl/plan.py:1-52, src/plan.py:1-39, src/ditxl/mod.py:1-80, src/common/arena.py:1-27, src/bertb/plan.py:1-32, src/codegen350/plan.py:1-38.
